# Will this change to a Trainium2 kernel pass its check?

The kernel runs 3 model parts in a row (sdxl, openelm, qwen317) on the 8 cores of one Trainium2 chip. It is written with Tile and Bass and kept as a source tree under src/, which a build step joins into one file. The check builds it, runs it in the instruction-level simulator with the race detector on, and compares the outputs with a reference. The source before the change passes.

## The change

~~~diff
--- a/src/schedule.py
+++ b/src/schedule.py
@@ -12,6 +12,9 @@
     for table in (s_plan.BANKS, e_plan.BANKS, q_plan.BANKS):
         k.t.plan_banks(table)
     return Stream(k, s_loads.loads(k) | e_loads.loads(k) | q_loads.loads(k))
+def probe(k, name):
+    with k.tc.collective(replica_groups=[list(range(8))], shared_outs=[k.t[name][:]], sems=0, stream="probe") as cc:
+        cc.wait_entry_barrier(synchronizes=[])
 def run(k):
     stream = plan(k)
     with k.tc.manual_schedule():
@@ -22,8 +25,10 @@
             consts.make(s)
         qkv.run(k)
         qkv.exchange(k)
+        probe(k, "qT")
         setup.load(k)
         attn.run(k)
+        probe(k, "mixS")
         attn.exchange(k)
         stream.go("wco", "gate", "up", hold=["opR", "ckR", "cvR"])
         rows.run(k)
~~~

## Review

The change adds a function named probe to src/schedule.py, which opens a collective with sems=0 and stream "probe" on tiles qT and mixS. Which lines of src/ open a collective, wait for an entry barrier, or name qT and mixS?

~~~text
$ grep -rnE 'collective|entry_barrier|shared_outs|"qT"|"mixS"|\bqT\b|mixS' src
src/sdxl/attn.py:24:            inst = s.pe.eng.matmul(ps[:, 256 * half:256 * half + 256], t["qT"][rows, i, 128 * j:128 * j + 128], keys[rows, i, :], start=True, stop=True)
src/sdxl/attn.py:67:        self.mixes[i] = s.act.take(s.pe, self.mixed, order(t["mixS"][0:m, i, :], "m r t"), order(mp[0:m, :], "r m t"))
src/sdxl/attn.py:75:                inst = s.pe.eng.matmul(ps[:, 0:width], t["mixS"][0:rows, i, 128 * m:128 * m + 128], t["s_wo"][0:rows, i, a:a + width], start=i == 0, stop=i == 2)
src/sdxl/attn.py:112:        s.finished(s.pe, "qT", "kTo", "kTr", "vo", "vr", "P", "PT", "ident", "mixS", "s_wo", "memT", "s_wckv")
src/sdxl/attn.py:113:        s.finished(s.act, "P", "PT", "mixS", "st2")
src/sdxl/plan.py:45:    ("qT", 187392, [128, 3, 256], BF16, "s_self", "s_self"),
src/sdxl/plan.py:52:    ("mixS", 52480, [128, 3, 256], BF16, "s_self", "s_self"),
src/sdxl/qkv.py:36:            project("q", i, m, HALF, lambda kk: t["s_wq"][:, kk, cols], hT, (dve, act)[i % 2], t["qT"][0:m, i, :], SCALE)
src/sdxl/qkv.py:39:        s.finished(act, "qT", "hT", "st1", "vecs0", "epsc", "memT", *k.pair)
src/sdxl/qkv.py:40:        s.finished(dve, "qT", "hT", "st1", "vecs0", "x0", "x1", "xn0", "xn1", *k.pair)
src/common/outputs.py:10:    with k.tc.collective(replica_groups=ALL, shared_outs=[dst[:] for dst, _ in pairs], sems=len(pairs), stream=name) as cc:
src/common/outputs.py:16:                cc.wait_entry_barrier(synchronizes=[])
src/common/exchange.py:8:    cc.wait_inc(recv, inc, acquire=acquire, block_collective=block)
src/common/exchange.py:10:    with k.tc.collective(replica_groups=ALL, shared_outs=acquire, sems=1) as cc:
src/common/exchange.py:13:    with k.tc.collective(replica_groups=ALL, shared_outs=[ap for _, acquire in groups for ap in acquire], sems=len(groups)) as cc:
src/common/exchange.py:18:    with k.tc.collective(replica_groups=ALL, shared_outs=acquire, sems=1) as cc:
src/common/exchange.py:23:        with k.tc.collective(replica_groups=ALL, shared_outs=[dst for dst, _ in pairs], sems=len(pairs)) as cc:
src/common/exchange.py:26:                cc.wait_inc(recv, count, acquire=[dst], block_collective=True)
src/common/exchange.py:38:    with k.tc.collective(replica_groups=ALL, shared_outs=[dst[:] for dst, _ in pairs], sems=len(pairs), stream=name) as cc:
~~~

The grep shows collectives in src/common/exchange.py and src/common/outputs.py, and the entry barrier with synchronizes=[] at line 16 of outputs.py. How do the collectives of exchange.py use the stream name and the sems?

~~~text
$ cat -n src/common/exchange.py | sed -n '1,60p'
1	from contextlib import contextmanager
2	from src.common.peers import arms, route
3	ALL = [list(range(8))]
4	def issue(cc, recv, sends, acquire, block=False):
5	    inc = 0
6	    for dst, src, kind, pattern, sizes in sends:
7	        inc += cc.remote_dma_broadcast_einops(dst, src, remote_sem=recv, sizes=sizes or None, **{kind: pattern})
8	    cc.wait_inc(recv, inc, acquire=acquire, block_collective=block)
9	def send(k, sends, acquire, block=False):
10	    with k.tc.collective(replica_groups=ALL, shared_outs=acquire, sems=1) as cc:
11	        issue(cc, *cc.sems, sends, acquire, block)
12	def send_groups(k, groups):
13	    with k.tc.collective(replica_groups=ALL, shared_outs=[ap for _, acquire in groups for ap in acquire], sems=len(groups)) as cc:
14	        for recv, (sends, acquire) in zip(cc.sems, groups):
15	            issue(cc, recv, sends, acquire)
16	@contextmanager
17	def around(k, sends, acquire):
18	    with k.tc.collective(replica_groups=ALL, shared_outs=acquire, sems=1) as cc:
19	        yield
20	        issue(cc, *cc.sems, sends, acquire)
21	def all_gather(k, pairs, block=False, apart=False):
22	    if apart:
23	        with k.tc.collective(replica_groups=ALL, shared_outs=[dst for dst, _ in pairs], sems=len(pairs)) as cc:
24	            counts = [cc.remote_dma_broadcast_einops(dst, src, remote_sem=recv, repeat="R p f -> S p R f") for recv, (dst, src) in zip(cc.sems, pairs)]
25	            for recv, count, (dst, _) in zip(cc.sems, counts, pairs):
26	                cc.wait_inc(recv, count, acquire=[dst], block_collective=True)
27	        return
28	    send(k, [(dst, src, "repeat", "R p f -> S p R f", {}) for dst, src in pairs], [dst for dst, _ in pairs], block)
29	def sums_to_owners(dst, tiles, parts):
30	    rows = 16 * parts
31	    return [(dst[rows * m:rows * m + rows].rearrange_multi_partition("(c t) r f -> c t r f", c=parts), src[:], "rearrange",
32	             "R (S t) (c f) -> S c t R f", dict(c=parts)) for m, src in enumerate(tiles)]
33	def scatter_sums(k, dst, tiles, parts):
34	    send(k, sums_to_owners(dst, tiles, parts), [dst[:]])
35	def scatter_around(k, dst, tiles, parts):
36	    return around(k, sums_to_owners(dst, tiles, parts), [dst[:]])
37	def to_sibling(k, name, pairs):
38	    with k.tc.collective(replica_groups=ALL, shared_outs=[dst[:] for dst, _ in pairs], sems=len(pairs), stream=name) as cc:
39	        for rank, arm in arms(k):
40	            keywords, engines = route(arm, rank, rank ^ 1)
41	            for recv, (dst, src) in zip(cc.sems, pairs):
42	                cc.remote_dma(dst[:], src[:], remote_sem=recv, **keywords)
43	            for recv, (dst, _) in zip(cc.sems, pairs):
44	                cc.wait_inc(recv, engines, acquire=[dst[:]])
~~~

The earlier collectives run with sems of at least 1. The grep showed no definition of the collective in src/, so it comes from the library. Which files of lib/concourse define collective, wait_entry_barrier, shared_outs and the stream argument?

~~~text
$ grep -rnE 'def collective|wait_entry_barrier|shared_outs|entry_barrier' lib/concourse
(library or docs, not printed)
~~~

The library grep pointed to lib/concourse/tile.py. Which lines of it define the collective context itself, its barrier and the meaning of stream?

~~~text
$ grep -rnE 'def _?collective|def .*barrier|stream: |stream=|stream is|allocate_collective|CollectiveBarrierKey' lib/concourse/tile.py
(library or docs, not printed)
~~~

What does the definition of the collective in lib/concourse/tile.py say of sems, stream, shared_outs and the order of its barrier signals?

~~~text
$ cat -n lib/concourse/tile.py | sed -n '2228,2307p'
(library or docs, not printed)
~~~

The definition of _collective_alloc is still unread. Where is it, and where are sems counted or refused?

~~~text
$ grep -rnE 'def _collective_alloc|sems >|sems ==|sems <|not sems|if sems|_get_or_alloc_barrier_monotonic_sems|_take_slots|emit_barrier|barrier_signals' lib/concourse/tile.py
(library or docs, not printed)
~~~

Line 2410 of lib/concourse/tile.py takes no completion slots when sems is zero, so zero is accepted there. Lines 2324 to 2400 open the allocation. What do they say of the entry barrier and the buffers it covers?

~~~text
$ cat -n lib/concourse/tile.py | sed -n '2324,2403p'
(library or docs, not printed)
~~~

Those lines ask for alternate_barrier_sems=True if what the body sends leaves any two cores of a group untied; the probe bodies hold no transfer. How are the signals and the wait target built at lines 2404 to 2480?

~~~text
$ cat -n lib/concourse/tile.py | sed -n '2404,2483p'
(library or docs, not printed)
~~~

Lines 2480 to 2482 show that step zero is issued at high priority on Pool. Which tiles and semaphores do lines 2483 to 2545 attach to the signal and to the wait?

~~~text
$ cat -n lib/concourse/tile.py | sed -n '2483,2545p'
(library or docs, not printed)
~~~

Line 2487 attaches the shared tile to the signal as a release, and line 2517 adds the signal's increments to an expected count on the stream's own semaphore. The second signal therefore depends on mixS. What orders mixS in src/sdxl/attn.py, and does attn.run hold a collective?

~~~text
$ cat -n src/sdxl/attn.py | sed -n '54,133p'
54	    def mix(self, i):
55	        s, t, m = self.s, self.s.k.t, SLOTS[i]
56	        heads = range(2 * i, 2 * i + m // 64)
57	        for hd in heads:
58	            s.pe.wait(*self.put[hd])
59	        mp = t.bank("attn", "mixed", i)[:, 0:256]
60	        for kt in range(4):
61	            v = (t["vo"], t["vr"])[kt // 2][:, kt % 2, :]
62	            for hd in heads:
63	                p = 64 * (hd % 2)
64	                inst = s.pe.eng.matmul(mp[p:p + 64, :], v[:, 64 * hd:64 * hd + 64], t["PT"][:, (0, 1, 0, 1, 2)[hd], kt, :], start=kt == 0, stop=kt == 3)
65	        self.mixed = s.pe.did(inst)
66	        order = lambda ap, axes: ap.rearrange(f"p ({axes}) -> p r m t", r=8, m=2)
67	        self.mixes[i] = s.act.take(s.pe, self.mixed, order(t["mixS"][0:m, i, :], "m r t"), order(mp[0:m, :], "r m t"))
68	    def project(self, m, slots):
69	        s, t, used = self.s, self.s.k.t, {}
70	        for n, ps in enumerate(t.banks("attn", f"out{m}")):
71	            a, width = 512 * n, min(512, 1280 - 512 * n)
72	            for i in slots:
73	                s.pe.wait(s.act, self.mixes[i])
74	                rows = SLOTS[i]
75	                inst = s.pe.eng.matmul(ps[:, 0:width], t["mixS"][0:rows, i, 128 * m:128 * m + 128], t["s_wo"][0:rows, i, a:a + width], start=i == 0, stop=i == 2)
76	            if slots[-1] == 2:
77	                lane = (s.dve, s.act)[(n + m) % 2]
78	                used[lane.name] = lane, lane.take(s.pe, s.pe.did(inst), t[f"opS{m}"][:, a:a + width], ps[:, 0:width])
79	                s.ready(*used[lane.name], s.k.pair[t.uses["attn"][f"out{m}"][n] // 2])
80	        for lane, n in used.values():
81	            s.ready(lane, n, t[f"opS{m}"])
82	def run(k):
83	    with section(k, "attn") as s:
84	        make_pairs(s)
85	        heads, source = Heads(s), cross_kv.Products(s)
86	        heads.scores(0)
87	        heads.scores(1)
88	        warm(s, 8, "attn")
89	        heads.normalize(0)
90	        for u in range(2, 10):
91	            heads.scores(u)
92	            if u < 4:
93	                warm(s, 1 + u % 2, "attn")
94	            source.go((0, 0, 0, 0, 3, 3, 2, 3, 3, 2)[u])
95	            heads.normalize(u - 1)
96	            heads.turn(u - 2)
97	            if u == 6:
98	                heads.mix(0)
99	        heads.normalize(9)
100	        put = source.take()
101	        warm(s, 3, "attn")
102	        heads.turn(8)
103	        heads.mix(1)
104	        heads.turn(9)
105	        s.pe.wait(s.act, max(put, heads.exp[9]))
106	        heads.project(0, (0,))
107	        heads.mix(2)
108	        s.ready(s.act, heads.mixes[2], k.pair[2])
109	        heads.project(0, (1,))
110	        heads.project(0, (2,))
111	        heads.project(1, (0, 1, 2))
112	        s.finished(s.pe, "qT", "kTo", "kTr", "vo", "vr", "P", "PT", "ident", "mixS", "s_wo", "memT", "s_wckv")
113	        s.finished(s.act, "P", "PT", "mixS", "st2")
114	        s.finished(s.dve, "P", "PT", "st2")
115	def exchange(k):
116	    t = k.t
117	    send_groups(k, [(sums_to_owners(t["opR"], [t["opS0"], t["opS1"]], 2), [t["opR"][:]]), cross_kv.sends(k)])
~~~

attn.run has no collective in lines 82 to 114; it ends by marking qT and mixS finished at lines 112 and 113, and the changed order puts the second probe behind that. An exchange among all cores between the two probes could order them. Which lines of src/ call the collective helpers, and does setup or cross_kv call one?

~~~text
$ grep -rnE '\b(send|send_groups|around|all_gather|scatter_sums|scatter_around|to_sibling|to_rank_zero)\(' src
src/sdxl/attn.py:117:    send_groups(k, [(sums_to_owners(t["opR"], [t["opS0"], t["opS1"]], 2), [t["opR"][:]]), cross_kv.sends(k)])
src/sdxl/ffn.py:51:    all_gather(k, [(t["h3Ra"][:], src[:, 0:half]), (t["h3Rb"][:], src[:, half:])], apart=True)
src/sdxl/ffn.py:53:    scatter_sums(k, k.t["rsR"], [k.t[f"rsS{m}"] for m in range(4)], 2)
src/sdxl/qkv.py:43:    to_sibling(k, "siblings", [(t["kTr"], t["kTo"]), (t["vr"], t["vo"])])
src/qwen317/intake.py:34:    to_rank_zero(k, "outputs", [(t["y0R"], t["y0"]), (t["y1R"], t["y1"])])
src/qwen317/ffn.py:57:    all_gather(k, [(t["q_hR"][:], t["q_hS"][:].rearrange("p a n -> p (a n)"))], block=True)
src/qwen317/ffn.py:70:    send(k, [(rows(n), t[f"q_rsS{n}"][:], "rearrange", "R (S t) f -> S t R f", {}) for n in range(4)], [t["q_rsR"][:]])
src/qwen317/ffn.py:90:    send(k, [(t["y2R"][:], t["y2"][:], "repeat", "R (q t) f -> S (R t) q f", dict(q=4))], [t["y2R"][:]])
src/common/outputs.py:9:def to_rank_zero(k, name, pairs):
src/common/exchange.py:9:def send(k, sends, acquire, block=False):
src/common/exchange.py:12:def send_groups(k, groups):
src/common/exchange.py:17:def around(k, sends, acquire):
src/common/exchange.py:21:def all_gather(k, pairs, block=False, apart=False):
src/common/exchange.py:28:    send(k, [(dst, src, "repeat", "R p f -> S p R f", {}) for dst, src in pairs], [dst for dst, _ in pairs], block)
src/common/exchange.py:33:def scatter_sums(k, dst, tiles, parts):
src/common/exchange.py:34:    send(k, sums_to_owners(dst, tiles, parts), [dst[:]])
src/common/exchange.py:35:def scatter_around(k, dst, tiles, parts):
src/common/exchange.py:36:    return around(k, sums_to_owners(dst, tiles, parts), [dst[:]])
src/common/exchange.py:37:def to_sibling(k, name, pairs):
src/openelm/ffn.py:43:    all_gather(k, [(t["e_hRa"][:], src[:, 0:half]), (t["e_hRb"][:], src[:, half:])], apart=True)
src/openelm/ffn.py:46:    return scatter_around(k, t["e_rsR"], [t["e_rsS0"], t["e_rsS1"]], 4)
src/openelm/qkv.py:64:    return around(k, [(t["kvR"][:].rearrange("p j (r e) -> p j r e", r=8), t["e_kvS"][:].rearrange("p (j e) -> p j e", j=3), "repeat",
~~~

The grep lists attn.exchange at src/sdxl/attn.py line 117 and the siblings exchange at src/sdxl/qkv.py line 43; setup and cross_kv are not among those calls. The number of barrier steps for a group of 8 is set at line 126 of lib/concourse/tile.py. Is it one step, in which each core tells the other cores directly?

~~~text
$ cat -n lib/concourse/tile.py | sed -n '120,160p'
(library or docs, not printed)
~~~

One device uses one signal per core. Both probes use the stream's one semaphore, and their bodies transfer nothing. Does the run report a semaphore race?

## Verdict

1. The change opens two collectives over 8 cores in stream "probe", with sems=0 and no transfer; both count on one barrier semaphore (tile.py 2404, 2517).
2. Data: the signals release qT and mixS, but no core writes them remotely. Finished entries (qkv.py 39 and 40, attn.py 112 and 113) give the signals something to wait for. A data race is unlikely; overlaps in the plans were not read.
3. Order: each core opens both probes in the same sequence. Each signal needs work that likely completes without the later probe. A deadlock is unlikely, though Pool's final order was not read.
4. Build: line 2410 accepts zero slots. Free semaphore ids were not counted, so refusal stays open and weighs little.
5. Counts: one device has one signal step (tile.py 145). Lines 2363 to 2367 ask for alternate_barrier_sems if what the body sends leaves any two cores of a group untied. The probes omit it.
6. Between the probes stand setup.load and attn.run. The helper calls in src/ show no exchange there: siblings precede the first probe and attn.exchange follows the second.
7. Core A may pass probe one and signal probe two while core C's first signal to core B is still under way. A's second increment can then meet B's first wait. This risk weighs most, and the detector likely reports it as a semaphore race.

Forecast: semaphore race.

## The check

~~~text
tile_stack_sdxl_openelm_qwen317.py: 41 modules, 1611 lines
E   concourse.bass_interp.WorkerRaceCondition: Worker process crashed during simulation: 1 (exit code 1), 2 (exit code 1), 4 (exit code 1), 6 (exit code 1), 7 (exit code 1), 8 (exit code 1)
E   Worker 1 raised bass_rust.SemaphoreRace: core 1 (I-1840) increments semaphore 254:monotonic_254 from 18 to 20 and is ordered neither after Pool (I-4035)'s wait for it >= 16 nor after core 6 (I-1529) (incremented it to 2), core 5 (I-1529) (incremented it to 4), core 1 (I-1529) (incremented it to 6), core 0 (I-1529) (incremented it to 8), core 3 (I-1529) (incremented it to 10), core 7 (I-1529) (incremented it to 12), core 2 (I-1529) (incremented it to 14), core 4 (I-1529) (incremented it to 16), which that wait counted: on hardware it may land first and be what that wait saw instead.
E   (The other workers' errors are in this exception's `raised`, and on stderr.)
1 failed
~~~

## Finding the cause

The run did report a SemaphoreRace, on semaphore 254, where core 1's increment from 18 to 20 is not ordered after Pool's wait for at least 16. The docstring at lines 2363 to 2367 of tile.py describes alternate_barrier_sems, with which such collectives on the same groups and stream alternate between two sets. Does one set per probe remove the race?

The message names monotonic_254: eight cores' I-1529 each add 2, from 0 to 16, and core 1's I-1840 then raises it from 18 to 20. Neither Pool's wait for at least 16 nor those eight increments are ordered before that raise. I-1529 is likely the first probe's signal and I-1840 the second's. Both probes take the stream's single barrier semaphore, because probe in src/schedule.py omits alternate_barrier_sems. A core passes the first wait, runs attn.run and signals again, although another core may still wait or its first signal may be under way. The probe body has no transfer or wait_inc that would tie the cores. The line of the change at fault is the collective line in probe, called twice.

~~~diff
--- a/src/schedule.py
+++ b/src/schedule.py
@@ -13,7 +13,7 @@
         k.t.plan_banks(table)
     return Stream(k, s_loads.loads(k) | e_loads.loads(k) | q_loads.loads(k))
 def probe(k, name):
-    with k.tc.collective(replica_groups=[list(range(8))], shared_outs=[k.t[name][:]], sems=0, stream="probe") as cc:
+    with k.tc.collective(replica_groups=[list(range(8))], shared_outs=[k.t[name][:]], sems=0, stream="probe", alternate_barrier_sems=True) as cc:
         cc.wait_entry_barrier(synchronizes=[])
 def run(k):
     stream = plan(k)
~~~

The kernel likely passes: each probe counts on its own barrier semaphore, so the second probe's increments cannot meet the first probe's wait. The cost is one more semaphore and Pool register; a shortage of either is the remaining risk.

~~~text
tile_stack_sdxl_openelm_qwen317.py: 41 modules, 1611 lines
Relative error of output 0 in the simulator: 4.892e-03
Relative error of output 1 in the simulator: 6.229e-03
Relative error of output 2 in the simulator: 7.330e-03
1 passed
~~~

## Why

In src/schedule.py the change calls probe twice, for qT and then mixS, in stream "probe" without alternate_barrier_sems; neither body sends anything, and no exchange stands between them. Both barriers count on one semaphore, so a core's second signal can reach a core that still waits for the first. The check raised SemaphoreRace on monotonic_254: core 1's increment from 18 to 20 was ordered neither after Pool's wait for at least 16 nor after the eight increments which that wait counted. The message does not name the probes, but adding alternate_barrier_sems=True to probe's collective line alone made the check pass; no run put an exchange between them instead. In these runs, two transfer-free collectives that counted on one barrier semaphore with no exchange between them raced, and giving each its own set held.

Read before the verdict: src/common/exchange.py:1-60, lib/concourse/tile.py:2228-2307, lib/concourse/tile.py:2324-2403, lib/concourse/tile.py:2404-2483, lib/concourse/tile.py:2483-2545, src/sdxl/attn.py:54-133, lib/concourse/tile.py:120-160.
